# Will this change to a Trainium2 kernel pass its check?

The kernel runs 3 model parts in a row (beit, qwen317, starcoder3) on the 8 cores of one Trainium2 chip. It is written with Tile and Bass and kept as a source tree under src/, which a build step joins into one file. The check builds it, runs it in the instruction-level simulator with the race detector on, and compares the outputs with a reference. The source before the change passes.

## The change

~~~diff
--- a/src/beit/fold.py
+++ b/src/beit/fold.py
@@ -32,6 +32,8 @@
     for j in range(FT):
         mm = nc.matmul(k.bank(3)[0:1, 128:256], b[:, j : j + 1], w[:, 2, j, :], start=j == 0, stop=j == FT - 1)
     mm.then_inc(s["w_b"], 1)
+def value_pe(k):
+    nc, s = k.nc.tensor, k.sem
     nc.wait_ge(s["w_d"], 4)
     nc.matmul(k.bank(2)[:, 0:128], k.sb("b_one")[0:1, :], k.sb("b_vrow")[0:1, :], start=True, stop=True).then_inc(s["w_b"], 1)
 def first_dve(k):
--- a/src/beit/ln1.py
+++ b/src/beit/ln1.py
@@ -76,7 +76,9 @@
             t.then_inc(s["l_tr"], 1)
         if i == 0:
             fold.bias_pe(k)
-            clock.spin(k, 7, 4)
+            clock.spin(k, 2, 4)
+        if i == 3:
+            fold.value_pe(k)
         if i == TILES:
             nc.wait_ge(s["w_d"], 5)
             consts.pe(k, 1)
--- a/src/common/consts.py
+++ b/src/common/consts.py
@@ -8,7 +8,7 @@
 WIDTH = tuple(sum(n for _, n in pack) for pack in PACKS)
 SEMS = ("c_pool", "c_d", "c_v0", "c_v1", "c_v2", "c_p")
 VECS = (7, 8, 9)
-PLACE = ((7, 0), (2, 0), (2, 64))
+PLACE = ((3, 600), (2, 0), (2, 64))
 MASKED = -1e30
 def rows():
     return [("ident", (128, 128), BF), ("flip", (128, 128), BF), ("pick", (128, 16), BF), ("spread", (128, 240), BF), ("ident32", (128, 128), F32), ("ones", (128, 128), BF),
--- a/src/main.py
+++ b/src/main.py
@@ -47,13 +47,13 @@
         k.sem = sems.take(tc, LOCAL, REMOTE)
         used = [n for n in plan.tensors if n not in (*second.FIRST_USED, *third.FIRST_USED)]
         end1, end2, end3 = (k.sem[f"end{n}"] for n in (1, 2, 3))
-        with tc.tile_critical(name="attention", done={(end1, 1): k.memory(used), (end1, 2): [k.y0_all[:, :]]}):
+        with tc.tile_critical(name="attention", done={(end1, 1): k.memory(used)}):
             first.sp(k)
             first.pe(k)
             first.act(k)
             first.dve(k)
             first.pool(k)
-        with tc.tile_critical(name="hidden", done={(end2, 1): k.memory(second.USED), (end2, 2): [k.y1_all[:, :]]}):
+        with tc.tile_critical(name="hidden", done={(end2, 1): k.memory(second.USED), (end2, 2): [k.y0_all[:, :], k.y1_all[:, :]]}):
             second.sp(k)
             second.pe(k)
             second.act(k)
--- a/src/sections/first.py
+++ b/src/sections/first.py
@@ -14,7 +14,7 @@
     k.nc.tensor.wait_ge(k.sem["c_pool"], 4)
     clock.spin(k, 3, 6)
     consts.pe(k, 0)
-    clock.spin(k, 3, 3)
+    clock.spin(k, 2, 3)
     b_ln1.pe(k)
     b_attn.pe(k)
     b_oproj.pe(k)
@@ -127,8 +127,6 @@
     q_qkv.value_pool(k, 1)
     for a in (0, 1):
         q_oproj.empty_pool(k, a)
-    for a in range(5):
-        b_tail.rows_pool(k, a)
     for a in (0, 1):
         q_oproj.norm_pool(k, a)
 def sp(k):
@@ -141,7 +139,4 @@
     for name, count in (("x_p", 4), ("t_a", 9), ("root", counts.ROOT_QMLP + 2), ("x_d", 6), ("h2_in0", 16)):
         k.nc.sync.wait_ge(k.sem[name], count)
     k.nc.sync.nop().then_inc(k.sem["end1"], 1)
-    for name, count in (("y0_in0", 32), ("y0_in1", 48)):
-        k.nc.sync.wait_ge(k.sem[name], count)
-    k.nc.sync.nop().then_inc(k.sem["end1"], 1)
 
--- a/src/sections/second.py
+++ b/src/sections/second.py
@@ -1,3 +1,4 @@
+from src.beit import tail as b_tail
 from src.beit.load import END as BEIT_END
 from src.common import mlp, stream
 from src.qwen import load as q_load
@@ -7,7 +8,7 @@
 from src.star import norm as s_norm
 Q, S = q_mlp.M, s_mlp.M
 FIRST_USED = ("q_recv", "q_y1T", "q_y1", "m_hid", "m_silu", "s_mom", "s_t", "s_h", "s_h_all", "s_wup", "s_wdown", "s_bd", "s_res", "s_part", "s_recv")
-USED = (*FIRST_USED, "ident", "pick", "ones32", "twos32", "eps5", "eps6", "warm", "vecs2", "q_h2_all", "q_wgu", "q_wdown", "q_part", "q_x1T",
+USED = (*FIRST_USED, "b_y0", "ident", "pick", "ones32", "twos32", "eps5", "eps6", "warm", "vecs2", "q_h2_all", "q_wgu", "q_wdown", "q_part", "q_x1T",
         "r_sq", "r_g", "r_tok", "r_rs")
 def pe(k):
     for u in (0, 1, 2):
@@ -65,6 +66,8 @@
     s_norm.norm_dve(k, 1)
     mlp.down_dve(k, S, 0)
 def pool(k):
+    for a in range(5):
+        b_tail.rows_pool(k, a)
     mlp.down_pool(k, Q, 0)
     s_norm.norm_pool(k, 0)
     mlp.down_pool(k, Q, 1)
@@ -80,7 +83,7 @@
     for name, count in (("m_ed", 7), ("m_ea", 7), ("f_p", 6)):
         sp.wait_ge(k.sem[name], count)
     sp.nop().then_inc(k.sem["end2"], 1)
-    for name, count in (("y1_in", 64),):
+    for name, count in (("y0_in0", 32), ("y0_in1", 48), ("y1_in", 64)):
         sp.wait_ge(k.sem[name], count)
     sp.nop().then_inc(k.sem["end2"], 1)
 
~~~

## Review

The diff moves PLACE in src/common/consts.py from bank 7 offset 0 to bank 3 offset 600, and moves clock.spin calls to bank 2. From consts.py: how is PLACE used, which size does each entry take, and which semaphores order the writes and reads there?

~~~text
$ cat -n src/common/consts.py | sed -n '1,75p'
1	from concourse import mybir
2	from src.common.kit import ADD, BF, F32, FREE
3	PACKS = (
4	    (("beit_b_q", 1), ("beit_b_k", 1)),
5	    (("beit_g_m", 8), ("beit_b_m", 8), ("beit_b_up", 4), ("beit_b_down", 8), ("beit_ls_m", 8)),
6	    (("qwen317_g_a", 16), ("qwen317_g_m", 16), ("starcoder3_g_m", 24), ("starcoder3_b_m", 24), ("starcoder3_b_up", 6)),
7	)
8	WIDTH = tuple(sum(n for _, n in pack) for pack in PACKS)
9	SEMS = ("c_pool", "c_d", "c_v0", "c_v1", "c_v2", "c_p")
10	VECS = (7, 8, 9)
11	PLACE = ((7, 0), (2, 0), (2, 64))
12	MASKED = -1e30
13	def rows():
14	    return [("ident", (128, 128), BF), ("flip", (128, 128), BF), ("pick", (128, 16), BF), ("spread", (128, 240), BF), ("ident32", (128, 128), F32), ("ones", (128, 128), BF),
15	            *((f"vecs{p}", (128, w), F32) for p, w in enumerate(WIDTH)),
16	            ("mask", (128, 128), BF), ("warm", (128, 8), F32), ("ones32", (128, 1), F32), ("twos32", (128, 1), F32), ("eps6", (128, 1), F32), ("eps5", (128, 1), F32)]
17	def column(k, name, j, n=1):
18	    for p, pack in enumerate(PACKS):
19	        at = 0
20	        for other, count in pack:
21	            if other == name:
22	                return k.sb(f"vecs{p}")[:, at + j : at + j + n]
23	            at += count
24	    raise KeyError(name)
25	def loads(k, engine, p):
26	    at = 0
27	    for name, n in PACKS[p]:
28	        src = k.ins[name][:].rearrange("(j f) -> j f", f=128)
29	        engine.dma_start(out=k.sb(f"vec_rows{p}")[at : at + n, :], in_=src).then_inc(k.sem[f"c_v{p}"], 16)
30	        at += n
31	def pool(k):
32	    nc, s = k.nc.gpsimd, k.sem["c_pool"]
33	    for name in ("ident", "flip", "mask"):
34	        nc.memset(k.sb(name)[:], 0.0).then_inc(s, 1)
35	    differ, least = mybir.AluOpType.not_equal, mybir.AluOpType.is_ge
36	    for n, (name, step, base, op, fill) in enumerate((("ident", -1, 0, differ, 1.0), ("flip", 1, -127, differ, 1.0), ("mask", -1, 0, least, MASKED))):
37	        t = k.sb(name)[:]
38	        nc.wait_ge(s, n + 1)
39	        nc.affine_select(out=t, in_=t, pattern=[[step, 128]], compare_op=op, fill=fill, base=base, channel_multiplier=1).then_inc(s, 1)
40	def dve(k):
41	    nc, s = k.nc.vector, k.sem
42	    for name, value in (("eps6", 1e-6), ("eps5", 1e-5), ("ones", 1.0), ("ones32", 1.0), ("twos32", 2.0), ("spread", 0.0)):
43	        nc.memset(k.sb(name)[:], value).then_inc(s["c_d"], 1)
44	def turned(k, p):
45	    return k.bank_bf(PLACE[p][0])[:, PLACE[p][1] : PLACE[p][1] + WIDTH[p]]
46	def vecs_dve(k, p):
47	    k.nc.vector.wait_ge(k.sem["c_p"], 3 if p else 1)
48	    k.nc.vector.tensor_copy(k.sb(f"vecs{p}")[:], turned(k, p)).then_inc(k.sem["c_d"], 1)
49	def dve_late(k):
50	    nc, s, ident = k.nc.vector, k.sem, k.sb("ident")
51	    nc.wait_ge(s["c_pool"], 4)
52	    nc.tensor_copy(k.sb("ident32")[:], ident[:]).then_inc(s["c_d"], 1)
53	    with k.nc.allow_low_precision("sums of zeros and one 1 are exact"):
54	        nc.tensor_reduce(k.sb("pick")[:], ident[:].rearrange("p (r q) -> p q r", q=16), axis=FREE, op=ADD).then_inc(s["c_d"], 1)
55	    nc.wait_ge(s["c_d"], 11)
56	    nc.tensor_copy(k.sb("spread")[:, 112:128], k.sb("pick")[:]).then_inc(s["c_d"], 1)
57	def pe(k, p):
58	    nc, s, n = k.nc.tensor, k.sem, WIDTH[p]
59	    nc.wait_ge(s["c_pool"], 4)
60	    nc.wait_ge(s[f"c_v{p}"], 16 * len(PACKS[p]))
61	    nc.transpose(turned(k, p), k.sb(f"vec_rows{p}")[0:n, :], k.sb("ident")[0:n, 0:n]).then_inc(s["c_p"], 1)
~~~

consts.py lines 44-61 show the answer: entry 0 is a transpose of WIDTH[0] = 2 columns into bank 3 at bf16 offset 600, released to the DVE copy by c_p at count 1. Hazards: bank 3 users before that copy, bank 2 spins, the moved value matmul, y0 rows on Pool. From the fold.py hunk: which regions of banks 2 and 3 are written and read there, and behind which waits?

~~~text
$ cat -n src/beit/fold.py | sed -n '1,75p'
1	from src.beit import load
2	from src.beit.config import FT
3	from src.common import consts, stream
4	from src.common.consts import VECS, column
5	from src.common.kit import ACT, ADD, F32, MUL
6	SEMS = ("w_pool", "w_act", "w_b", "w_d")
7	ON_ACT = (1, 3, 5, 7)
8	def ready(k, engine, n=3):
9	    for m in range(n):
10	        stream.landed(k, engine, load.WQKV + m)
11	def scale_pool(k):
12	    nc, s = k.nc.gpsimd, k.sem
13	    nc.wait_ge(s["w_d"], 1)
14	    ready(k, nc)
15	    for j in range(FT):
16	        if j not in ON_ACT:
17	            nc.tensor_scalar(k.sb("b_wf")[:, :, j, :], k.sb("b_wqkv")[:, :, j, :], k.sb("b_g32")[:, j : j + 1], 0.0, MUL, ADD).then_inc(s["w_pool"], 1)
18	def scale_act(k):
19	    nc, s = k.nc.scalar, k.sem
20	    nc.wait_ge(s["w_d"], 1)
21	    ready(k, nc)
22	    for j in ON_ACT:
23	        nc.activation(k.sb("b_wf")[:, :, j, :], k.sb("b_wqkv")[:, :, j, :], ACT.Copy, scale=k.sb("b_g32")[:, j : j + 1]).then_inc(s["w_act"], 1)
24	def bias_pe(k):
25	    nc, s, w, b = k.nc.tensor, k.sem, k.sb("b_wqkv"), k.sb("b_gb")[:, 1, :]
26	    nc.wait_ge(s["w_d"], 1)
27	    ready(k, nc)
28	    for n in range(2):
29	        for j in range(FT):
30	            mm = nc.matmul(k.bank(3)[:, n : n + 1], w[:, n, j, :], b[:, j : j + 1], start=j == 0, stop=j == FT - 1)
31	    mm.then_inc(s["w_b"], 1)
32	    for j in range(FT):
33	        mm = nc.matmul(k.bank(3)[0:1, 128:256], b[:, j : j + 1], w[:, 2, j, :], start=j == 0, stop=j == FT - 1)
34	    mm.then_inc(s["w_b"], 1)
35	    nc.wait_ge(s["w_d"], 4)
36	    nc.matmul(k.bank(2)[:, 0:128], k.sb("b_one")[0:1, :], k.sb("b_vrow")[0:1, :], start=True, stop=True).then_inc(s["w_b"], 1)
37	def first_dve(k):
38	    nc, s = k.nc.vector, k.sem
39	    nc.wait_ge(s["b_ga"], 32)
40	    nc.memset(k.sb("b_one")[0:1, :], 1.0)
41	    nc.tensor_copy(k.sb("b_g32")[:], k.sb("b_gb")[:, 0, :]).then_inc(s["w_d"], 1)
42	def bias_dve(k):
43	    nc, s = k.nc.vector, k.sem
44	    nc.wait_ge(s["w_b"], 2)
45	    consts.vecs_dve(k, 0)
46	    nc.wait_ge(s["c_d"], VECS[0])
47	    nc.tensor_scalar(k.sb("b_q8")[:], k.bank(3)[:, 0:1], column(k, "beit_b_q", 0), 0.125, ADD, MUL).then_inc(s["w_d"], 1)
48	    nc.tensor_scalar(k.sb("b_kb")[:], k.bank(3)[:, 1:2], column(k, "beit_b_k", 0), 0.0, ADD, ADD).then_inc(s["w_d"], 1)
49	    nc.tensor_copy(k.sb("b_vrow")[0:1, :], k.bank(3)[0:1, 128:256]).then_inc(s["w_d"], 1)
50	def value_dve(k):
51	    nc, s = k.nc.vector, k.sem
52	    nc.wait_ge(s["w_b"], 3)
53	    stream.landed(k, nc, load.BV)
54	    nc.tensor_tensor(k.sb("b_bvb")[:], k.bank(2)[:, 0:128], k.sb("b_bv")[:], ADD).then_inc(s["w_d"], 1)
~~~

fold.py lines 30-36 and 47-54 show the answer: bank 3 float32 columns 0, 1 and 128 to 255, and bank 2 columns 0 to 127 for the value row that value_dve reads after w_b 3. From the ln1.py hunk: where do the DVE halves run relative to bias_dve and value_dve?

~~~text
$ cat -n src/beit/ln1.py | sed -n '1,80p'
1	from src.beit import fold, load
2	from src.beit.config import FT, TILES
3	from src.common import clock, consts, stream
4	from src.common.counts import ROOT_LN1, STAT_LN1
5	from src.common.kit import ACT, ADD, MUL, SUB
6	SEMS = ("l_z", "l_st", "l_hn", "l_tr", "l_ev", "l_qk", "l_v", "l_qe", "l_ve")
7	def dve(k):
8	    nc, s = k.nc.vector, k.sem
9	    x, bn, mv = k.sb("b_x"), k.sb("b_bn"), k.sb("b_mv")
10	    for i in range(TILES + 4):
11	        if i < TILES:
12	            stream.landed(k, nc, load.X[i])
13	            for c in range(2):
14	                nc.bn_stats(out=bn[:, i, c, :], in_=x[:, i, c * 512 : (c + 1) * 512]).then_inc(s["l_st"], 1)
15	            nc.wait_ge(s["l_st"], 2 * i + 2)
16	            nc.bn_aggr(out=mv[:, i, :], in_=bn[:, i, :, :]).then_inc(s["stat"], 1)
17	        if i == 0:
18	            fold.first_dve(k)
19	            normalize(k, 0)
20	        if 2 <= i <= TILES:
21	            normalize(k, i - 1)
22	        if i == 3:
23	            fold.bias_dve(k)
24	        if i == 4:
25	            fold.value_dve(k)
26	        if i == TILES + 3:
27	            consts.vecs_dve(k, 1)
28	            consts.vecs_dve(k, 2)
29	        if i >= 4:
30	            n = i - 4
31	            nc.wait_ge(s["l_v"], n + 1)
32	            if n == 0:
33	                nc.wait_ge(s["w_d"], 5)
34	            nc.tensor_tensor(k.sb("b_v")[:, n, :], k.bank(6 + n % 2)[:, 0:128], k.sb("b_bvb")[:], ADD).then_inc(s["l_ve"], 1)
35	def normalize(k, n):
36	    nc, s, rs = k.nc.vector, k.sem, k.sb("b_rs")[:, n : n + 1]
37	    nc.wait_ge(s["root"], ROOT_LN1 + n + 1)
38	    nc.reciprocal(rs, rs).then_inc(s["flip"], 1)
39	    nc.wait_ge(s["flip"], ROOT_LN1 + n + 1)
40	    nc.tensor_scalar(k.sb("b_h")[:, n, :], k.sb("b_x")[:, n, :], k.sb("b_mv")[:, n, 0:1], rs, SUB, MUL).then_inc(s["l_hn"], 1)
41	def zeros_dve(k):
42	    for head in range(2):
43	        other = slice(64 - head * 64, 128 - head * 64)
44	        k.nc.vector.memset(k.sb("b_qT")[other, head, :], 0.0).then_inc(k.sem["l_z"], 1)
45	def act(k):
46	    nc, s, hT = k.nc.scalar, k.sem, k.sb("b_hT")
47	    for i in range(TILES + 3):
48	        if i < TILES:
49	            nc.wait_ge(s["stat"], STAT_LN1 + i + 1)
50	            nc.activation(k.sb("b_rs")[:, i : i + 1], k.sb("b_mv")[:, i, 1:2], ACT.Sqrt, bias=k.sb("eps6")[:]).then_inc(s["root"], 1)
51	        if i == 0:
52	            fold.scale_act(k)
53	        if 2 <= i <= TILES + 1:
54	            n = i - 2
55	            nc.wait_ge(s["l_tr"], n + 1)
56	            nc.activation(hT[:, :, n * 128 : (n + 1) * 128], k.bank_bf(n % 2).rearrange("p (j t) -> p j t", j=FT), ACT.Copy).then_inc(s["l_ev"], 1)
57	        if i >= 3:
58	            n = i - 3
59	            ps, at = k.bank(4 + n % 2), slice(n * 128, (n + 1) * 128)
60	            nc.wait_ge(s["l_qk"], 2 * n + 2)
61	            if n == 0:
62	                nc.wait_ge(s["w_d"], 3)
63	            for head in range(2):
64	                own = slice(head * 64, head * 64 + 64)
65	                nc.activation(k.sb("b_qT")[own, head, at], ps[own, 0:128], ACT.Identity, bias=k.sb("b_q8")[own], scale=0.125).then_inc(s["l_qe"], 1)
66	            nc.activation(k.sb("b_kT")[:, at], ps[:, 128:256], ACT.Identity, bias=k.sb("b_kb")[:]).then_inc(s["l_qe"], 1)
67	def pe(k):
68	    nc, s, h, hT, w = k.nc.tensor, k.sem, k.sb("b_h"), k.sb("b_hT"), k.sb("b_wf")
69	    for i in range(TILES + 1):
70	        if i < TILES:
71	            nc.wait_ge(s["l_hn"], i + 1)
72	            if i >= 2:
73	                nc.wait_ge(s["l_ev"], i - 1)
74	            for j in range(FT):
75	                t = nc.transpose(k.bank_bf(i % 2)[:, j * 128 : (j + 1) * 128], h[:, i, j::FT], k.sb("ident")[:])
76	            t.then_inc(s["l_tr"], 1)
77	        if i == 0:
78	            fold.bias_pe(k)
79	            clock.spin(k, 7, 4)
80	        if i == TILES:
~~~

From the first.py hunks: in which order does the PE program of the first section run?

~~~text
$ cat -n src/sections/first.py | sed -n '1,80p'
1	from src.beit import attn as b_attn
2	from src.beit import fold as b_fold
3	from src.beit import ln1 as b_ln1
4	from src.beit import load as b_load
5	from src.beit import mlp as b_mlp
6	from src.beit import oproj as b_oproj
7	from src.beit import tail as b_tail
8	from src.common import clock, consts, counts, stream
9	from src.qwen import attn as q_attn
10	from src.qwen import load as q_load
11	from src.qwen import oproj as q_oproj
12	from src.qwen import qkv as q_qkv
13	def pe(k):
14	    k.nc.tensor.wait_ge(k.sem["c_pool"], 4)
15	    clock.spin(k, 3, 6)
16	    consts.pe(k, 0)
17	    clock.spin(k, 3, 3)
18	    b_ln1.pe(k)
19	    b_attn.pe(k)
20	    b_oproj.pe(k)
21	    b_mlp.up_pe(k)
22	    for a in range(5):
23	        b_mlp.down_pe(k, a)
24	        if a in (2, 3):
25	            b_tail.reduce_pe(k, a - 2)
26	        if a in (3, 4):
27	            b_tail.square_pe(k, a - 3)
28	    q_qkv.pe(k, 0, 0, 16)
29	    for a in (2, 3, 4):
30	        b_tail.reduce_pe(k, a)
31	    q_qkv.pe(k, 1, 0, 8)
32	    q_attn.turn_pe(k, 0)
33	    q_qkv.pe(k, 1, 8, 12)
34	    q_attn.scores_pe(k, 0)
35	    q_qkv.pe(k, 1, 12, 16)
36	    q_attn.weights_pe(k, 0)
37	    q_attn.mix_pe(k, 0)
38	    q_oproj.pe(k, 0)
39	    q_attn.turn_pe(k, 1)
40	    q_attn.scores_pe(k, 1)
41	    q_attn.weights_pe(k, 1)
42	    q_attn.mix_pe(k, 1)
43	    q_oproj.pe(k, 1)
44	    for a in range(5):
45	        b_tail.rows_pe(k, a)
46	    for a in (0, 1):
47	        q_oproj.sum_pe(k, a)
48	        q_oproj.square_pe(k, a)
49	def act(k):
50	    b_load.gains(k, k.nc.scalar)
51	    consts.loads(k, k.nc.scalar, 0)
52	    b_ln1.act(k)
53	    b_attn.act(k)
54	    b_oproj.act(k)
55	    b_mlp.up_act(k)
56	    for a in range(5):
57	        b_mlp.down_act(k, a)
58	        if a in (2, 3):
59	            b_tail.square_act(k, a - 2)
60	        if a in (3, 4):
61	            b_tail.square_out(k, a - 3)
62	    q_qkv.order_act(k, 0)
63	    q_qkv.order_act(k, 1)
64	    q_qkv.root_act(k, 0)
65	    q_qkv.root_act(k, 1)
66	    q_qkv.empty_act(k, 0)
67	    q_attn.soft_act(k, 0)
68	    q_qkv.empty_act(k, 1)
69	    q_attn.mix_act(k, 0)
70	    q_oproj.empty_act(k, 0)
71	    q_attn.soft_act(k, 1)
72	    q_attn.mix_act(k, 1)
73	    k.warm("Sqrt", 2)
74	    q_oproj.empty_act(k, 1)
75	    for a in range(5):
76	        b_tail.rows_act(k, a)
77	    for a in (0, 1):
78	        q_oproj.rows_act(k, a)
79	def dve(k):
80	    consts.dve(k)
~~~

ln1.py lines 10-37 show that DVE runs bias_dve at i 3 and value_dve at i 4, after normalize of tile 3; first.py lines 14-18 show the spins and consts.pe in PE order. From the PE loop in ln1.py, cut at line 80: which waits and banks do the products of each tile use, and where do they stand relative to the new value_pe?

~~~text
$ cat -n src/beit/ln1.py | sed -n '67,115p'
67	def pe(k):
68	    nc, s, h, hT, w = k.nc.tensor, k.sem, k.sb("b_h"), k.sb("b_hT"), k.sb("b_wf")
69	    for i in range(TILES + 1):
70	        if i < TILES:
71	            nc.wait_ge(s["l_hn"], i + 1)
72	            if i >= 2:
73	                nc.wait_ge(s["l_ev"], i - 1)
74	            for j in range(FT):
75	                t = nc.transpose(k.bank_bf(i % 2)[:, j * 128 : (j + 1) * 128], h[:, i, j::FT], k.sb("ident")[:])
76	            t.then_inc(s["l_tr"], 1)
77	        if i == 0:
78	            fold.bias_pe(k)
79	            clock.spin(k, 7, 4)
80	        if i == TILES:
81	            nc.wait_ge(s["w_d"], 5)
82	            consts.pe(k, 1)
83	            consts.pe(k, 2)
84	            clock.spin(k, 3, 4)
85	        if i >= 1:
86	            n = i - 1
87	            if n == 0:
88	                nc.wait_ge(s["w_pool"], FT - len(fold.ON_ACT))
89	                nc.wait_ge(s["w_act"], len(fold.ON_ACT))
90	            nc.wait_ge(s["l_ev"], n + 1)
91	            if n >= 2:
92	                nc.wait_ge(s["l_qe"], 3 * (n - 1))
93	                nc.wait_ge(s["l_ve"], n - 1)
94	            at = slice(n * 128, (n + 1) * 128)
95	            for m in range(3):
96	                for j in range(FT):
97	                    wj, hj = w[:, m, j, :], hT[:, j, at]
98	                    out = k.bank(6 + n % 2)[:, 0:128] if m == 2 else k.bank(4 + n % 2)[:, m * 128 : (m + 1) * 128]
99	                    mm = nc.matmul(out, hj if m == 2 else wj, wj if m == 2 else hj, start=j == 0, stop=j == FT - 1)
100	                mm.then_inc(s["l_v" if m == 2 else "l_qk"], 1)
~~~

ln1.py lines 85-100 show the answer: products go to banks 4 to 7, the l_qe and l_ve waits begin at n 2 (i 3), after value_pe, and lines 80-84 write bank 2 after w_d 5. The spins' bytes remain open. The first.py and second.py hunks move the y0 rows: where do b_y0, y0_in, rows_pool, end1 and spin stand?

~~~text
$ grep -rnE 'b_y0|y0_in|y0_all|rows_pool|end1|def spin|def memory|"y_[a-z]+"|s_y0' src
src/qwen/oproj.py:53:    y0 = k.sb("b_y0T")[:, a, :].unsqueeze(1).to_broadcast([128, 2, 128])
src/main.py:44:        k.y0_all = nc.dram_tensor("y0_all", [640, 1024], BF)
src/main.py:49:        end1, end2, end3 = (k.sem[f"end{n}"] for n in (1, 2, 3))
src/main.py:50:        with tc.tile_critical(name="attention", done={(end1, 1): k.memory(used), (end1, 2): [k.y0_all[:, :]]}):
src/main.py:63:        nc.sync.dma_start(out=outs[0][:, :], in_=k.y0_all[:, :])
src/sections/third.py:6:SENDS = {"a_sent": 5, "h_sent": 4, "d_sent": 5, "y_sent": 4, "p_sent": 6, "sent": 19}
src/sections/third.py:23:    s_mlp.rows_pool(k, 0)
src/sections/third.py:25:    s_mlp.rows_pool(k, 1)
src/sections/first.py:131:        b_tail.rows_pool(k, a)
src/sections/first.py:143:    k.nc.sync.nop().then_inc(k.sem["end1"], 1)
src/sections/first.py:144:    for name, count in (("y0_in0", 32), ("y0_in1", 48)):
src/sections/first.py:146:    k.nc.sync.nop().then_inc(k.sem["end1"], 1)
src/sections/second.py:71:    s_norm.rows_pool(k, 0)
src/sections/second.py:75:    s_norm.rows_pool(k, 1)
src/common/clock.py:1:def spin(k, bank, count):
src/common/kit.py:16:    def memory(self, names):
src/common/counts.py:1:SEMS = ("root", "flip", "stat", "sent", "end1", "end2", "end3")
src/beit/tail.py:5:SEMS = ("t_p", "t_d", "t_a", "t_g", "y_sent")
src/beit/tail.py:7:REMOTE = ("y_in0", "y_in1", "ss_in0", "ss_in1", "y0_in0", "y0_in1")
src/beit/tail.py:29:    nc.tensor_tensor(k.sb("b_y0T")[:, a, :], tmp.rearrange("p j q -> p (j q)"), k.sb("b_xbT")[:, a, :, :].rearrange("p j q -> p (j q)"), ADD).then_inc(s["t_d"], 1)
src/beit/tail.py:33:    nc.activation(k.sb("b_ysq")[:, a, :], k.sb("b_y0T")[:, a, :], ACT.Square).then_inc(s["t_a"], 1)
src/beit/tail.py:50:        op = nc.tensor_tensor(rows.tiles(out[:, n, :]), rows.tiles(k.sb("b_y0T")[:, a, :]), rows.each_token(column(k, "qwen317_g_a", 8 * n, 8), 8), MUL)
src/beit/tail.py:54:    exchange.spread(k, k.sb("q_h_all")[:, a, :, :], k.sb("b_hg")[:, a, :], "R p t -> S p R t", f"y_in{a}", "y_sent")
src/beit/tail.py:57:    exchange.spread(k, k.sb("q_ss_all")[:, a : a + 1], k.sb("q_ss")[:, a : a + 1], "R q c -> S (R q) c", f"ss_in{a}", "y_sent")
src/beit/tail.py:64:    nc.transpose(k.bank_bf(a % 2)[:, 0:128], k.sb("b_y0T")[:, a, :], k.sb("ident")[:]).then_inc(s["t_p"], 1)
src/beit/tail.py:68:    nc.activation(k.sb("b_y0")[:, a, :], k.bank_bf(a % 2)[:, 0:128], ACT.Copy).then_inc(s["t_a"], 1)
src/beit/tail.py:69:def rows_pool(k, a):
src/beit/tail.py:71:    out = k.y0_all[ORDER[a] * 128 : ORDER[a] * 128 + 128, :]
src/beit/tail.py:72:    exchange.spread(k, out, k.sb("b_y0")[:, a, :], "R (j q) f -> S (R q) (j f)", f"y0_in{int(a >= EARLY)}", "sent", q=16)
src/beit/plan.py:22:                      ("b_bdl", (128, 8), F32), ("b_lsmT", (128, 8), F32), ("b_xbT", (128, 5, 8, 16), F32), ("b_y0T", (128, 5, 128), BF),
src/beit/plan.py:23:                      ("b_ytmp", (128, 2, 8, 16), F32), ("b_ysq", (128, 2, 128), BF), ("b_y0", (128, 5, 128), BF))
src/star/norm.py:45:def rows_pool(k, a):
src/star/mlp.py:57:def rows_pool(k, a):
src/star/load.py:10:    up, free = rows(k, "starcoder3_w_up"), (("x_p", 3), ("y_sent", 64), ("h2_in1", 16))
~~~

The grep shows tail.py lines 68-72: ACT fills b_y0 and rows_pool spreads it into y0_all under the semaphore sent; beit/plan.py line 23 declares b_y0; clock.py holds spin. From main.py: who is told that b_y0 and y0_all are done, and where does plan come from?

~~~text
$ cat -n src/main.py | sed -n '1,75p'
1	from concourse import mybir
2	from src.beit import attn as b_attn
3	from src.beit import fold as b_fold
4	from src.beit import ln1 as b_ln1
5	from src.beit import load as b_load
6	from src.beit import mlp as b_mlp
7	from src.beit import oproj as b_oproj
8	from src.beit import plan as b_plan
9	from src.beit import tail as b_tail
10	from src.common import arena, consts, counts, mlp, sems, stream
11	from src.common.kit import BF, Kit
12	from src.common.layout import CONSTS, W1
13	from src.qwen import attn as q_attn
14	from src.qwen import load as q_load
15	from src.qwen import oproj as q_oproj
16	from src.qwen import plan as q_plan
17	from src.qwen import qkv as q_qkv
18	from src.star import mlp as s_mlp
19	from src.star import norm as s_norm
20	from src.sections import first, second, third
21	from src.star import plan as s_plan
22	ALL = ("core_a", "core_b", "hbm")
23	def input_shard_spec():
24	    spec = {f"beit_w_{n}": (None, ALL) for n in ("q", "k", "v", "up")}
25	    spec |= {f"beit_b_{n}": (ALL,) for n in ("q", "k", "v", "up")}
26	    spec |= {"beit_pos_bias": (ALL, None), "beit_w_down": (ALL, None)}
27	    spec |= {f"qwen317_w_{n}": (None, ALL) for n in ("q", "k", "v", "gate", "up")}
28	    spec |= {f"qwen317_w_{n}": (ALL, None) for n in ("o", "down")}
29	    spec |= {"starcoder3_w_up": (None, ALL), "starcoder3_b_up": (ALL,), "starcoder3_w_down": (ALL, None)}
30	    return spec
31	LOCAL = [*stream.names(), *counts.SEMS, *consts.SEMS, *b_load.SEMS, *b_fold.SEMS, *b_ln1.SEMS, *b_attn.SEMS, *b_oproj.SEMS, *b_mlp.SEMS, *b_tail.SEMS,
32	         *q_load.SEMS, *q_qkv.SEMS, *q_attn.SEMS, *q_oproj.SEMS, *mlp.SEMS, *s_norm.SEMS, *s_mlp.SEMS]
33	REMOTE = [*b_attn.REMOTE, *b_oproj.REMOTE, *b_mlp.REMOTE, *b_tail.REMOTE, *q_oproj.REMOTE, *mlp.REMOTE, *s_norm.REMOTE, *s_mlp.REMOTE]
34	def tile_stack_beit_qwen317_starcoder3_kernel(tc, ins, outs):
35	    nc = tc.nc
36	    base = -(-nc.sbuf_base // 32) * 32
37	    with nc.sbuf_tensor([128, arena.SIZE], mybir.dt.uint8) as slab:
38	        plan = arena.Arena(nc, slab, base, arena.psum_tensor(nc))
39	        rows, end = arena.stack(CONSTS, *consts.rows())
40	        assert end <= W1, end
41	        for part in (rows, b_plan.plan(), q_plan.plan(), s_plan.plan()):
42	            plan.place(part)
43	        k = Kit(tc, ins, outs, plan)
44	        k.y0_all = nc.dram_tensor("y0_all", [640, 1024], BF)
45	        k.y1_all = nc.dram_tensor("y1_all", [256, 2048], BF)
46	        k.y2_all = nc.dram_tensor("y2_all", [256, 3072], BF)
47	        k.sem = sems.take(tc, LOCAL, REMOTE)
48	        used = [n for n in plan.tensors if n not in (*second.FIRST_USED, *third.FIRST_USED)]
49	        end1, end2, end3 = (k.sem[f"end{n}"] for n in (1, 2, 3))
50	        with tc.tile_critical(name="attention", done={(end1, 1): k.memory(used), (end1, 2): [k.y0_all[:, :]]}):
51	            first.sp(k)
52	            first.pe(k)
53	            first.act(k)
54	            first.dve(k)
55	            first.pool(k)
56	        with tc.tile_critical(name="hidden", done={(end2, 1): k.memory(second.USED), (end2, 2): [k.y1_all[:, :]]}):
57	            second.sp(k)
58	            second.pe(k)
59	            second.act(k)
60	            second.dve(k)
61	            second.pool(k)
62	        nc.sync.dma_start(out=outs[1][:, :], in_=k.y1_all[:, :])
63	        nc.sync.dma_start(out=outs[0][:, :], in_=k.y0_all[:, :])
64	        with tc.tile_critical(name="last", done={(end3, 1): [*k.memory(third.USED), k.y2_all[:, :]]}):
65	            third.sp(k)
66	            third.pe(k)
67	            third.act(k)
68	            third.dve(k)
69	            third.pool(k)
70	        nc.sync.dma_start(out=outs[2][:, :], in_=k.y2_all[:, :])
~~~

main.py lines 48-69 show the answer: b_y0 counts as done at end1 1, and after the change again at end2 1, while y0_all is done at end2 2; the output copy of y0_all follows. From beit/plan.py line 23 of the grep: at which offset does b_y0 lie, and with which stack of tensors?

~~~text
$ cat -n src/beit/plan.py | sed -n '1,45p'
1	from src.common.arena import stack
2	from src.common.kit import BF, F32
3	from src.common.layout import ACTS, TAIL, W1
4	def plan():
5	    weights, _ = stack(W1, ("b_toep", (128, 2, 1152), BF), ("b_wqkv", (128, 3, 8, 128), BF), ("b_wo", (128, 8, 1024), BF),
6	                       ("b_wup", (128, 8, 512), BF), ("b_wdown", (128, 4, 1024), BF))
7	    folded, _ = stack(W1 + 35_328, ("b_wf", (128, 3, 8, 128), BF), ("b_bvb", (128, 128), F32), ("b_vrow", (1, 128), F32), ("b_one", (1, 128), F32),
8	                      ("b_kb", (128, 1), F32))
9	    weights2, _ = stack(ACTS + 40_960, ("b_p", (128, 3, 640), BF))
10	    packs, _ = stack(ACTS + 55_296, ("vec_rows0", (128, 128), BF), ("vec_rows1", (128, 128), BF), ("vec_rows2", (128, 128), BF))
11	    first, _ = stack(ACTS, ("b_x", (128, 5, 1024), BF), ("b_hT", (128, 8, 640), BF))
12	    attn, end = stack(ACTS + 20_480, ("b_qT", (128, 2, 640), BF), ("b_kT", (128, 640), BF), ("b_v", (128, 5, 128), BF),
13	                      ("b_pT", (128, 2, 640), BF), ("b_mix", (128, 5, 128), BF), ("b_gb", (128, 2, 8), BF), ("b_g32", (128, 8), F32))
14	    assert end <= ACTS + 30_720
15	    ring, _ = stack(ACTS + 30_720, ("b_h", (128, 5, 1024), BF))
16	    mlp, _ = stack(ACTS, ("b_h2T_all", (128, 8, 8, 80), BF), ("b_recv", (128, 5, 1024), BF), ("b_part", (128, 5, 1024), BF),
17	                   ("b_hidT", (128, 4, 640), BF), ("b_h2", (80, 1024), BF), ("b_h2T", (128, 8, 80), BF))
18	    keep, end = stack(ACTS + 40_960, ("b_x1", (80, 1024), F32), ("b_xb", (80, 1024), F32), ("b_bo", (80, 1024), BF),
19	                      ("b_lsa", (80, 1024), BF), ("b_mixo", (80, 1024), BF), ("b_mixT", (128, 8, 80), BF), ("b_bv", (128, 128), BF),
20	                      ("b_xown", (80, 1024), BF), ("b_bn", (128, 5, 2, 6), F32), ("b_mv", (128, 5, 2), F32), ("b_rs", (128, 5), F32),
21	                      ("b_nmax", (128, 10), F32), ("b_sum", (128, 10), F32), ("b_rec", (128, 10), F32), ("b_q8", (128, 1), F32),
22	                      ("b_bdl", (128, 8), F32), ("b_lsmT", (128, 8), F32), ("b_xbT", (128, 5, 8, 16), F32), ("b_y0T", (128, 5, 128), BF),
23	                      ("b_ytmp", (128, 2, 8, 16), F32), ("b_ysq", (128, 2, 128), BF), ("b_y0", (128, 5, 128), BF))
24	    assert end <= TAIL, end - ACTS
25	    return weights + weights2 + packs + folded + first + attn + ring + mlp + keep
~~~

beit/plan.py lines 18-23 show the answer: b_y0 is last in the stack from ACTS + 40960; terms before it are 17920 bytes through b_xown, 488 for b_bn to b_lsmT unpadded, then 5376, hence ACTS + 64744 or slightly more. Which second-section tensors of the other plans could share it, what are ACTS and TAIL, and which bytes does spin write?

~~~text
$ grep -rnE '\("[qsmrf]_[A-Za-z0-9_]+", \(|^(ACTS|TAIL|W1|CONSTS|[A-Z0-9_]+, ?[A-Z0-9_, ]+) = |bank\(bank|stack\((ACTS|TAIL)|\(k\.y0_all|k\.sem\["sent"\]|"sent"|s\["sent"\]' src
src/qwen/config.py:1:T, D, DH, FF = 256, 2048, 128, 768
src/qwen/config.py:2:TILES, FT, MT = T // 128, D // 128, FF // 128
src/qwen/attn.py:5:MX, SUM = 20, 28
src/qwen/plan.py:6:    weights, end = stack(W2, ("q_wqkv", (128, 16, 512), BF), ("q_wo", (128, 2, 2048), BF), ("q_wgu", (128, 3, 2, 16, 256), BF), ("q_wdown", (128, 6, 2048), BF))
src/qwen/plan.py:8:    early, end = stack(TAIL, ("q_ss", (16, 2), F32), ("q_ss_all", (128, 2), F32), ("q_cs", (128, 2, 2, 64), BF), ("q_gn", (128, 2, 128), BF))
src/qwen/plan.py:9:    attn, end = stack(W1, ("q_tab", (128, 2, 4, 3, 64), F32), ("q_un", (128, 2, 512), F32), ("q_rope", (128, 2, 4, 3, 64), F32), ("q_junk", (128, 3, 128), BF),
src/qwen/plan.py:10:                      ("q_qk", (128, 2, 3, 128), BF), ("q_qkT", (128, 2, 3, 128), BF), ("q_v", (128, 2, 128), BF), ("q_p", (128, 2, 2, 256), BF),
src/qwen/plan.py:11:                      ("q_pT", (128, 2, 4, 128), BF), ("q_mixT", (128, 2, 2, 128), BF), ("q_small", (128, 64), F32))
src/qwen/plan.py:14:    recv, end = stack(W1 + 35_328, ("q_recv_o", (128, 2, 2048), BF))
src/qwen/plan.py:16:    recv2, _ = stack(W2, ("q_recv", (128, 2, 2048), BF))
src/qwen/plan.py:17:    wide, _ = stack(ACTS, ("q_h_all", (128, 2, 8, 256), BF), ("q_h2_all", (128, 2, 8, 256), BF))
src/qwen/plan.py:18:    turned = stack(ACTS + 8_192, ("q_hT0", (128, 16, 128), BF))[0] + stack(ACTS + 30_720, ("q_hT1", (128, 16, 128), BF))[0]
src/qwen/plan.py:19:    part, _ = stack(ACTS + 30_720, ("q_part", (128, 2, 2048), BF))
src/qwen/plan.py:20:    acts, end = stack(ACTS + 40_960, ("q_x1T", (128, 2, 256), F32), ("q_h2T", (128, 2, 256), BF), ("q_y1T", (128, 2, 256), BF), ("q_y1", (128, 2, 256), BF),
src/qwen/plan.py:21:                      *mlp.ROWS, ("r_sq", (128, 2, 256), F32), ("r_g", (128, 2, 384), F32), ("r_tok", (128, 2, 64), F32), ("r_rs", (128, 2, 16), F32),
src/qwen/plan.py:22:                      ("s_mom", (128, 2, 48), F32), ("s_h", (128, 2, 384), BF))
src/qwen/qkv.py:7:RS, SSU, FR, FS = 0, 2, 8, 16
src/qwen/oproj.py:74:    exchange.spread(k, k.sb("q_h2_all")[:, a, :, :], k.sb("q_h2T")[:, a, :], "R p c -> S p R c", f"h2_in{a}", "sent")
src/sections/third.py:6:SENDS = {"a_sent": 5, "h_sent": 4, "d_sent": 5, "y_sent": 4, "p_sent": 6, "sent": 19}
src/sections/second.py:8:Q, S = q_mlp.M, s_mlp.M
src/common/clock.py:4:        k.nc.tensor.matmul(k.bank(bank), ident, ident.unsqueeze(1).to_broadcast([128, 4, 128]), start=True, stop=True)
src/common/kit.py:4:ADD, SUB, MUL = mybir.AluOpType.add, mybir.AluOpType.subtract, mybir.AluOpType.mult
src/common/kit.py:5:POW, MAX = mybir.AluOpType.pow, mybir.AluOpType.max
src/common/mlp.py:3:CHUNKS, CHUNK = 3, 256
src/common/mlp.py:6:ROWS = [("m_hid", (128, 2, 6, 128), BF), ("m_silu", (128, 2, CHUNK), BF)]
src/common/counts.py:1:SEMS = ("root", "flip", "stat", "sent", "end1", "end2", "end3")
src/common/counts.py:2:ROOT_LN1, ROOT_LN2, ROOT_QIN, ROOT_QK, ROOT_QMLP, ROOT_STAR = 0, 5, 6, 8, 10, 12
src/common/counts.py:3:STAT_LN1, STAT_LN2, STAT_QMLP, STAT_STAR = 0, 5, 6, 8
src/common/layout.py:1:CONSTS = 0
src/common/layout.py:2:W1 = 3_328
src/common/layout.py:4:ACTS = W2 + 98_304
src/common/layout.py:5:TAIL = ACTS + 66_176
src/common/exchange.py:2:LANDED, SENT = 16, 16
src/beit/config.py:1:T, D, HEADS, DH, FF = 640, 1024, 2, 64, 512
src/beit/config.py:2:TILES, FT, MT = T // 128, D // 128, FF // 128
src/beit/tail.py:72:    exchange.spread(k, out, k.sb("b_y0")[:, a, :], "R (j q) f -> S (R q) (j f)", f"y0_in{int(a >= EARLY)}", "sent", q=16)
src/beit/attn.py:5:UNITS, DEPTH = 2 * TILES, 3
src/beit/plan.py:9:    weights2, _ = stack(ACTS + 40_960, ("b_p", (128, 3, 640), BF))
src/beit/plan.py:10:    packs, _ = stack(ACTS + 55_296, ("vec_rows0", (128, 128), BF), ("vec_rows1", (128, 128), BF), ("vec_rows2", (128, 128), BF))
src/beit/plan.py:11:    first, _ = stack(ACTS, ("b_x", (128, 5, 1024), BF), ("b_hT", (128, 8, 640), BF))
(55 lines in all)
~~~

layout.py lines 4-5 put TAIL at ACTS + 66176; clock.py line 4 writes a whole bank; qwen/plan.py lines 17-22 show stacks from ACTS, 8192, 30720 and 40960, the last summing to 16896 bytes, short of b_y0. Apart from s_mom and s_h, the star tensors of FIRST_USED were cut off. main.py line 21 points to star/plan.py: does any of them cover ACTS + 64744 to TAIL?

~~~text
$ cat -n src/star/plan.py | sed -n '1,40p'
1	from src.common.arena import stack
2	from src.common.kit import BF, F32
3	from src.common.layout import ACTS, W1, W2
4	def plan():
5	    up, end = stack(W1, ("s_wup", (128, 24, 768), BF), ("s_bd", (128, 3, 128), BF), ("s_res", (128, 2, 3, 128), F32))
6	    assert end <= W2
7	    recv, end = stack(W2 + 8_192, ("s_recv", (128, 2, 3072), BF), ("s_y2", (128, 2, 3, 128), BF), ("s_t", (128, 2, 256), F32))
8	    assert end <= W2 + 24_576
9	    down, _ = stack(W2 + 24_576, ("s_wdown", (128, 6, 3072), BF))
10	    wide, end = stack(ACTS + 16_384, ("s_h_all", (128, 2, 8, 384), BF), ("s_part", (128, 2, 3072), BF))
11	    assert end == ACTS + 40_960
12	    return up + recv + down + wide
~~~

star/plan.py lines 5-10 show the answer: its stacks start at W1, W2 + 8192, W2 + 24576 and ACTS + 16384, the last ending at ACTS + 40960, so b_y0 is not met. Open from beit/plan.py lines 5-8: b_vrow and b_one lie under b_wdown. Which loads and waits guard b_wdown, what does rows_pool wait on, and who waits on sent or uses banks 2 and 3?

~~~text
$ grep -rnE 'b_wdown|WDOWN|beit_w_down|"l_ve"|"l_v"|SENDS|"sent"|\["t_a"\]|"t_a"|b_vrow|\.bank(_bf)?\([23]\)|"w_b"|"w_d"|"c_p"' src
src/qwen/mlp.py:7:    down, down_load, part, recv = "q_wdown", load.WDOWN, "q_part", "q_recv"
src/qwen/attn.py:12:        t = nc.transpose(k.bank_bf(2)[:, h * 128 : (h + 1) * 128], k.sb("q_qk")[:, a, h, :], k.sb("ident")[:])
src/qwen/attn.py:20:        ps = k.bank(3)[:, g * 256 : g * 256 + 128 * (a + 1)]
src/qwen/attn.py:50:    nc.tensor_copy(k.sb("q_qkT")[:, a, :, :], k.bank_bf(2)[:, 0:384].rearrange("p (h t) -> p h t", h=3)).then_inc(s["q_td"], 1)
src/qwen/attn.py:57:    nc.tensor_reduce(mx, k.bank(3)[:, 0:512].rearrange("p (g r) -> p g r", g=2)[:, :, 0 : 128 * (a + 1)], axis=FREE, op=MAX, negate=True).then_inc(s["q_sd"], 1)
src/qwen/attn.py:66:        nc.activation(k.sb("q_p")[:, a, g, 0 : 128 * (a + 1)], k.bank(3)[:, g * 256 : g * 256 + 128 * (a + 1)], ACT.Exp, bias=small[:, MX + n : MX + n + 1],
src/qwen/load.py:6:WDOWN = WGU + 6
src/qwen/load.py:7:END = WDOWN + 6
src/qwen/oproj.py:45:    rows.add_up(k, k.bank(3), k.sb("q_recv_o")[:, a, :], FT).then_inc(s["x_p"], 1)
src/qwen/oproj.py:49:    nc.matmul(k.bank(3)[:, 256:272], k.sb("ones32")[:].to_broadcast([128, 128]), k.sb("r_tok")[:, a, 0:16], start=True, stop=True).then_inc(s["x_p"], 1)
src/qwen/oproj.py:54:    nc.tensor_tensor(x1.rearrange("p (n c) -> p n c", n=2), k.bank(3)[:, 0:256].rearrange("p (n c) -> p n c", n=2), y0, ADD).then_inc(s["x_d"], 1)
src/qwen/oproj.py:65:    nc.activation(k.sb("r_rs")[:, a, :], k.bank(3)[:, 256:272], ACT.Sqrt, bias=k.sb("eps6")[:], scale=1.0 / D).then_inc(s["root"], 1)
src/qwen/oproj.py:74:    exchange.spread(k, k.sb("q_h2_all")[:, a, :, :], k.sb("q_h2T")[:, a, :], "R p c -> S p R c", f"h2_in{a}", "sent")
src/main.py:26:    spec |= {"beit_pos_bias": (ALL, None), "beit_w_down": (ALL, None)}
src/sections/third.py:6:SENDS = {"a_sent": 5, "h_sent": 4, "d_sent": 5, "y_sent": 4, "p_sent": 6, "sent": 19}
src/sections/third.py:30:    for name, n in SENDS.items():
src/sections/first.py:141:    for name, count in (("x_p", 4), ("t_a", 9), ("root", counts.ROOT_QMLP + 2), ("x_d", 6), ("h2_in0", 16)):
src/common/counts.py:1:SEMS = ("root", "flip", "stat", "sent", "end1", "end2", "end3")
src/common/consts.py:9:SEMS = ("c_pool", "c_d", "c_v0", "c_v1", "c_v2", "c_p")
src/common/consts.py:47:    k.nc.vector.wait_ge(k.sem["c_p"], 3 if p else 1)
src/common/consts.py:61:    nc.transpose(turned(k, p), k.sb(f"vec_rows{p}")[0:n, :], k.sb("ident")[0:n, 0:n]).then_inc(s["c_p"], 1)
src/beit/tail.py:5:SEMS = ("t_p", "t_d", "t_a", "t_g", "y_sent")
src/beit/tail.py:15:        nc.wait_ge(s["t_a"], a)
src/beit/tail.py:33:    nc.activation(k.sb("b_ysq")[:, a, :], k.sb("b_y0T")[:, a, :], ACT.Square).then_inc(s["t_a"], 1)
src/beit/tail.py:36:    nc.wait_ge(s["t_a"], a + 1)
src/beit/tail.py:44:    nc.activation(k.sb("q_ss")[:, a : a + 1], k.bank(4 + a)[0:16, 0:1], ACT.Copy).then_inc(s["t_a"], 1)
src/beit/tail.py:56:    k.nc.gpsimd.wait_ge(k.sem["t_a"], a + 3)
src/beit/tail.py:63:        nc.wait_ge(s["t_a"], a + 3)
src/beit/tail.py:68:    nc.activation(k.sb("b_y0")[:, a, :], k.bank_bf(a % 2)[:, 0:128], ACT.Copy).then_inc(s["t_a"], 1)
src/beit/tail.py:70:    k.nc.gpsimd.wait_ge(k.sem["t_a"], a + 5)
src/beit/tail.py:72:    exchange.spread(k, out, k.sb("b_y0")[:, a, :], "R (j q) f -> S (R q) (j f)", f"y0_in{int(a >= EARLY)}", "sent", q=16)
src/beit/mlp.py:37:        stream.landed(k, nc, load.WDOWN)
src/beit/mlp.py:45:            mm = nc.matmul(k.bank(PAIR[a] + n), k.sb("b_hidT")[:, m, a * 128 : (a + 1) * 128], k.sb("b_wdown")[:, m, n * 512 : (n + 1) * 512], start=m == 0, stop=m == MT - 1)
src/beit/attn.py:15:    nc.wait_ge(s["l_ve"], TILES)
src/beit/plan.py:6:                       ("b_wup", (128, 8, 512), BF), ("b_wdown", (128, 4, 1024), BF))
src/beit/plan.py:7:    folded, _ = stack(W1 + 35_328, ("b_wf", (128, 3, 8, 128), BF), ("b_bvb", (128, 128), F32), ("b_vrow", (1, 128), F32), ("b_one", (1, 128), F32),
src/beit/fold.py:6:SEMS = ("w_pool", "w_act", "w_b", "w_d")
src/beit/fold.py:13:    nc.wait_ge(s["w_d"], 1)
src/beit/fold.py:20:    nc.wait_ge(s["w_d"], 1)
src/beit/fold.py:26:    nc.wait_ge(s["w_d"], 1)
(79 lines in all)
~~~

The list was cut at 40 of 79 lines: tail.py line 70 makes rows_pool wait on t_a, and first.py line 141 holds end1 until t_a 9, but the lines do not show what frees b_wdown's bytes or the star uses of sent. Followed from the fold stack and tail.py line 72: which guards name l_ve or l_v, and where is sent waited on?

~~~text
$ grep -rnE '"(sent|l_ve|l_v|l_qk|l_qe|w_b)"|wait_ge\(.*(sent|name)\b|free = |end2|def spread' src
src/qwen/oproj.py:23:        k.nc.vector.wait_ge(k.sem["h_sent"], 4 * exchange.SENT)
src/qwen/oproj.py:29:        k.nc.scalar.wait_ge(k.sem["h_sent"], 4 * exchange.SENT)
src/qwen/oproj.py:74:    exchange.spread(k, k.sb("q_h2_all")[:, a, :, :], k.sb("q_h2T")[:, a, :], "R p c -> S p R c", f"h2_in{a}", "sent")
src/main.py:49:        end1, end2, end3 = (k.sem[f"end{n}"] for n in (1, 2, 3))
src/main.py:56:        with tc.tile_critical(name="hidden", done={(end2, 1): k.memory(second.USED), (end2, 2): [k.y1_all[:, :]]}):
src/sections/third.py:6:SENDS = {"a_sent": 5, "h_sent": 4, "d_sent": 5, "y_sent": 4, "p_sent": 6, "sent": 19}
src/sections/third.py:31:        sp.wait_ge(k.sem[name], n * exchange.SENT)
src/sections/first.py:142:        k.nc.sync.wait_ge(k.sem[name], count)
src/sections/first.py:145:        k.nc.sync.wait_ge(k.sem[name], count)
src/sections/second.py:81:        sp.wait_ge(k.sem[name], count)
src/sections/second.py:82:    sp.nop().then_inc(k.sem["end2"], 1)
src/sections/second.py:84:        sp.wait_ge(k.sem[name], count)
src/sections/second.py:85:    sp.nop().then_inc(k.sem["end2"], 1)
src/common/stream.py:10:            sp.wait_ge(k.sem[name], count)
src/common/mlp.py:32:        engine.wait_ge(s["p_sent"], M.sent)
src/common/counts.py:1:SEMS = ("root", "flip", "stat", "sent", "end1", "end2", "end3")
src/common/exchange.py:3:def spread(k, out, src, pattern, landed, sent, **sizes):
src/beit/tail.py:72:    exchange.spread(k, out, k.sb("b_y0")[:, a, :], "R (j q) f -> S (R q) (j f)", f"y0_in{int(a >= EARLY)}", "sent", q=16)
src/beit/mlp.py:50:        nc.wait_ge(s["a_sent"], exchange.SENT * TILES)
src/beit/mlp.py:56:        nc.wait_ge(s["a_sent"], exchange.SENT * TILES)
src/beit/attn.py:14:    nc.wait_ge(s["l_qe"], 3 * TILES)
src/beit/attn.py:15:    nc.wait_ge(s["l_ve"], TILES)
src/beit/fold.py:6:SEMS = ("w_pool", "w_act", "w_b", "w_d")
src/beit/fold.py:31:    mm.then_inc(s["w_b"], 1)
src/beit/fold.py:34:    mm.then_inc(s["w_b"], 1)
src/beit/fold.py:36:    nc.matmul(k.bank(2)[:, 0:128], k.sb("b_one")[0:1, :], k.sb("b_vrow")[0:1, :], start=True, stop=True).then_inc(s["w_b"], 1)
src/beit/fold.py:44:    nc.wait_ge(s["w_b"], 2)
src/beit/fold.py:52:    nc.wait_ge(s["w_b"], 3)
src/beit/load.py:27:    out.append((k.sb("b_wdown")[:], rows(k, "beit_w_down"), (("l_qe", 3 * TILES), ("l_ve", TILES))))
src/beit/ln1.py:6:SEMS = ("l_z", "l_st", "l_hn", "l_tr", "l_ev", "l_qk", "l_v", "l_qe", "l_ve")
src/beit/ln1.py:31:            nc.wait_ge(s["l_v"], n + 1)
src/beit/ln1.py:34:            nc.tensor_tensor(k.sb("b_v")[:, n, :], k.bank(6 + n % 2)[:, 0:128], k.sb("b_bvb")[:], ADD).then_inc(s["l_ve"], 1)
src/beit/ln1.py:60:            nc.wait_ge(s["l_qk"], 2 * n + 2)
src/beit/ln1.py:65:                nc.activation(k.sb("b_qT")[own, head, at], ps[own, 0:128], ACT.Identity, bias=k.sb("b_q8")[own], scale=0.125).then_inc(s["l_qe"], 1)
src/beit/ln1.py:66:            nc.activation(k.sb("b_kT")[:, at], ps[:, 128:256], ACT.Identity, bias=k.sb("b_kb")[:]).then_inc(s["l_qe"], 1)
src/beit/ln1.py:92:                nc.wait_ge(s["l_qe"], 3 * (n - 1))
src/beit/ln1.py:93:                nc.wait_ge(s["l_ve"], n - 1)
src/beit/ln1.py:100:                mm.then_inc(s["l_v" if m == 2 else "l_qk"], 1)
src/beit/oproj.py:36:    nc.wait_ge(k.sem["l_ve"], TILES)
src/star/norm.py:49:        exchange.spread(k, out, k.sb("q_y1")[:, a, n * 128 : (n + 1) * 128], "R (j q) c -> S (R q) (j c)", "y1_in", "sent", q=16)
(43 lines in all)
~~~

The last result shows that beit/load.py line 27 holds the b_wdown load for l_qe 3 * TILES and l_ve TILES. Among its printed lines no wait names sent directly; third.py line 31 waits by SENDS, and three of 43 lines were cut.

## Verdict

1. The change moves the first vector transpose to bank 3, the value matmul to tile 3, two spins to bank 2, and the y0 sends to the second section.
2. Bank 7: before, PE waited for w_d 4 before its spin and tile products. Now it does not, but the transpose has left bank 7.
3. Bank 3: bf16 columns 600 and 601 are bytes 1200 to 1203; fold.py uses bytes 0 to 7 and 512 to 1023. A spin fills a bank (clock.py:4), but spin 3, 6 precedes the transpose, and the next in ln1.py:84 follows w_d 5. Column 0 already survives later starts in that bank.
4. Bank 2: both spins precede value_pe on PE; the transposes in ln1.py:82-83 follow w_d 5.
5. Order: value_pe needs w_d 4 from bias_dve at DVE step 3, which needs w_b 2 and c_p 1, given by PE earlier. value_dve follows normalize 3. No cycle appears.
6. b_vrow lies under b_wdown, whose load waits for l_qe and l_ve (load.py:27), after value_dve.
7. b_y0: end1 waits for t_a 9. Its bytes start at ACTS + 64744 or later; the second-section stacks read end below. y0_all is finished at end2 2 after y0_in0 32 and y0_in1 48.
8. Open: exchange.py's body, Tile's treatment of y0_all and three cut grep lines; likely harmless. Step 3 weighs most and comes out safe.

Forecast: passes.

## The check

~~~text
tile_stack_beit_qwen317_starcoder3.py: 36 modules, 1639 lines
Relative error of output 0 in the simulator: 3.366e-03
Relative error of output 1 in the simulator: 4.791e-03
Relative error of output 2 in the simulator: 5.373e-03
1 passed
~~~

## What the pass rests on

The changed kernel passed, with errors of 3.366e-03 to 5.373e-03. Followed from consts.py line 45 and clock.py line 4: the transpose goes through bank_bf, the spins through bank. From kit.py, named by the earlier greps: are bank and bank_bf two tensors over the same bytes, so that a spin left in bank 3 would be seen by the read of the vectors?

~~~text
$ cat -n src/common/kit.py | sed -n '1,45p'
1	from concourse import mybir
2	BF = mybir.dt.bfloat16
3	F32 = mybir.dt.float32
4	ADD, SUB, MUL = mybir.AluOpType.add, mybir.AluOpType.subtract, mybir.AluOpType.mult
5	POW, MAX = mybir.AluOpType.pow, mybir.AluOpType.max
6	FREE = mybir.AxisListType.X
7	ACT = mybir.ActivationFunctionType
8	CORES = 8
9	GROUP = [list(range(CORES))]
10	class Kit:
11	    def __init__(self, tc, ins, outs, arena):
12	        self.tc, self.nc, self.ins, self.outs, self.arena = tc, tc.nc, ins, outs, arena
13	        self.sem = {}
14	    def sb(self, name):
15	        return self.arena.tensors[name]
16	    def memory(self, names):
17	        return [*(self.sb(name)[:] for name in names), self.arena.psum[:]]
18	    def bank(self, b, n=1):
19	        return self.arena.psum[:, b * 512 : (b + n) * 512]
20	    def bank_bf(self, b, n=1):
21	        return self.bank(b, n).bitcast(BF)
22	    def warm(self, name, n):
23	        self.nc.scalar.activation(self.sb("warm")[:, n : n + 1], self.sb("eps6")[:], getattr(ACT, name))
~~~

kit.py lines 18-21 show the answer: bank_bf is a bitcast of the bank slice of one psum tensor, so the tensor-identity check would not separate them. The other candidate is the PLACE bank itself: bank 7 would be met by the product of tile 1 with no wait on w_d 4 before it. How do the libraries decide a RaceCondition, by order or by time?

~~~text
$ grep -rnE 'RaceCondition|race_detect|happens.before|vector clock|class .*Race' lib/concourse
(library or docs, not printed)
~~~

The grep shows lib/concourse/race_detector.pyi with the class RaceCondition at line 41, a PsumBankConflict at line 44 and the class RaceDetector at line 112; it does not yet say whether order or time decides. From those lines: on what ground does the detector report two accesses, and what does PsumBankConflict cover?

~~~text
$ cat -n lib/concourse/race_detector.pyi | sed -n '1,80p'
(library or docs, not printed)
~~~

The class RaceDetector at line 112, named by the grep, lies after lines 1 to 80.

~~~text
$ cat -n lib/concourse/race_detector.pyi | sed -n '81,160p'
(library or docs, not printed)
~~~

race_detector.pyi lines 44-50 describe PsumBankConflict; one of its cases is a pair of accesses by two engines to the same PSUM bank, in the same 32-partition quadrant, that no order connects, where a read counts too and the bytes need not overlap. This patch puts the first vectors back in bank 7 and leaves the rest. Is the product of tile 1 reported against the copy by DVE?

Bank 3 keeps the first vectors away from the value products in banks 6 and 7. In bank 7 they are read by vecs_dve at DVE step 3, after normalize of tile 2. PE writes bank 7 for n 1 at i 2, after l_hn 3, l_ev 2, w_pool and w_act, none of which follows that copy. The wait for w_d 4 in value_pe comes at i 3, too late. Without the new place, the copy and the product are unordered.

~~~diff
--- a/src/common/consts.py
+++ b/src/common/consts.py
@@ -8,7 +8,7 @@
 WIDTH = tuple(sum(n for _, n in pack) for pack in PACKS)
 SEMS = ("c_pool", "c_d", "c_v0", "c_v1", "c_v2", "c_p")
 VECS = (7, 8, 9)
-PLACE = ((3, 600), (2, 0), (2, 64))
+PLACE = ((7, 0), (2, 0), (2, 64))
 MASKED = -1e30
 def rows():
     return [("ident", (128, 128), BF), ("flip", (128, 128), BF), ("pick", (128, 16), BF), ("spread", (128, 240), BF), ("ident32", (128, 128), F32), ("ones", (128, 128), BF),
~~~

Data race: the race detector should stop the run with a RaceCondition, likely PsumBankConflict, between the Tensor Engine product in bank 7 and the DVE copy of vecs0.

~~~text
tile_stack_beit_qwen317_starcoder3.py: 36 modules, 1639 lines
E   concourse.bass_interp.WorkerRaceCondition: Worker process crashed during simulation: 1 (exit code 1), 2 (exit code 1), 3 (exit code 1), 4 (exit code 1), 5 (exit code 1), 6 (exit code 1), 7 (exit code 1), 8 (exit code 1)
E   Worker 1 raised bass_rust.PsumBankConflict: PSUM bank conflict (core 0): PE WRITE(psum_all) and the earlier DVE READ(psum_all) both use PSUM bank 7, partitions 0-31, and nothing orders them: the earlier instruction is DVE instruction #29 and engine PE is only synchronized with DVE instructions through #28. Two engines may not access one 2048-byte PSUM bank within the same 32-partition quadrant at the same time, reads included and whether or not their bytes overlap (here partitions 0-127 on DVE and 0-127 on PE): the bank is one single-ported RAM per partition and the hardware does not arbitrate. On trn2 the NEFF runs to completion and NRT reports TRAINIUM_NC_ERROR_TYPE_PSUM_COLLISION (NRT_EXEC_COMPLETED_WITH_ERR, code 1004), a colliding read can return corrupted data and a colliding Activation or DVE write is mostly dropped; measured for every pairing of a PE write, an Activation read or write and a DVE read or write in one block, clean across quadrants and across banks. Order the two with a semaphore wait, or put them on different banks. (neuron-cc's scheduler fences such pairs, 
E   Prior Instruction I-1458 : DVE TensorCopy wait:S[c_p]>=1 out=[dt.float32@timed_kernel/vecs0_101_set:[[2, 128], [1, 2]]] in=[dt.bfloat16@psum_all_set+7168:[[8192, 128], [1, 2]]]  update:S[c_d]++1 layer=timed_kernel
E   Current Instruction I-442 :  PE Matmult out=[dt.float32@psum_all_set+3584:[[4096, 128], [1, 128]]] in=[dt.bfloat16@timed_kernel/b_wf_119_set+2048:[[3072, 128], [1, 128]], dt.bfloat16@timed_kernel/b_hT_125_set+128:[[5120, 128], [1, 128]]] start_tensor_calc=True stop_tensor_calc=False tile_size=(128, 128) tile_position=(0, 0)  layer=timed_kernel
E   Prior READ AP: PhysicalAccessPattern(ap=[[8192, 128], [1, 2]], offset=7168, dtype=dt.bfloat16, dynamic_ap_info=None, memref='psum_all', memsetref='psum_all_set', shape_register=None, bass_ap=None)
E   Current WRITE AP: PhysicalAccessPattern(ap=[[4096, 128], [1, 128]], offset=3584, dtype=dt.float32, dynamic_ap_info=None, memref='psum_all', memsetref='psum_all_set', shape_register=None, bass_ap=None)
E   Prior Instruction Traceback:
E     File "test_sim_stack_beit_qwen317_starcoder3.py", line 1161, in test_tile_stack_beit_qwen317_starcoder3
E       _rtest()
E     File "test_sim_stack_beit_qwen317_starcoder3.py", line 867, in test_tile_stack_beit_qwen317_starcoder3
E       _ret = tile_stack_beit_qwen317_starcoder3_kernel(tc, ins, outs)
E     File "src/main.py:54, in tile_stack_beit_qwen317_starcoder3_kernel
E       sections_first__dve(k)
E     File "src/sections/first.py:82, in sections_first__dve
E       beit_ln1__dve(k)
E     File "src/beit/ln1.py:23, in beit_ln1__dve
E       beit_fold__bias_dve(k)
E     File "src/beit/fold.py:47, in beit_fold__bias_dve
E       common_consts__vecs_dve(k, 0)
E     File "src/common/consts.py:48, in common_consts__vecs_dve
E       k.nc.vector.tensor_copy(k.sb(f"vecs{p}")[:], common_consts__turned(k, p)).then_inc(k.sem["c_d"], 1)
E   Current Instruction Traceback:
E     File "test_sim_stack_beit_qwen317_starcoder3.py", line 1161, in test_tile_stack_beit_qwen317_starcoder3
E       _rtest()
E     File "test_sim_stack_beit_qwen317_starcoder3.py", line 867, in test_tile_stack_beit_qwen317_starcoder3
E       _ret = tile_stack_beit_qwen317_starcoder3_kernel(tc, ins, outs)
E     File "src/main.py:52, in tile_stack_beit_qwen317_starcoder3_kernel
E       sections_first__pe(k)
E     File "src/sections/first.py:18, in sections_first__pe
E       beit_ln1__pe(k)
E     File "src/beit/ln1.py:101, in beit_ln1__pe
E       mm = nc.matmul(out, hj if m == 2 else wj, wj if m == 2 else hj, start=j == 0, stop=j == beit_config__FT - 1)
E   (The other workers' errors are in this exception's `raised`, and on stderr.)
1 failed
~~~

## Why

Before the change, bias_pe in src/beit/fold.py waited for w_d 4, which DVE signals after copying vecs0, before PE ran its bank 7 spin and the bank 7 product of tile 1. The change moves that wait to loop step 3 of src/beit/ln1.py, behind that product, and moves the vecs0 transpose to bank 3 in src/common/consts.py, where bias_dve copies it after w_b 2 and the next bank 3 spin follows w_d 5. The changed kernel passed; with only PLACE set back to bank 7 it failed with PsumBankConflict between that DVE copy and a PE matmul. The runs do not isolate the moved spins, value_pe or the y0 sends. Here the vecs0 transpose in bank 7 passed with the early w_d 4 wait and failed with the late one; in bank 3 it passed with the late one.

Read before the verdict: src/common/consts.py:1-75, src/beit/fold.py:1-75, src/beit/ln1.py:1-80, src/sections/first.py:1-80, src/beit/ln1.py:67-115, src/main.py:1-75, src/beit/plan.py:1-45, src/star/plan.py:1-40.
